# Will this change to a Trainium2 kernel pass its check?

The kernel runs 3 model parts in a row (starcoder3, gmlpb, pe) on the 8 cores of one Trainium2 chip. It is written with Tile and Bass and kept as a source tree under src/, which a build step joins into one file. The check builds it, runs it in the instruction-level simulator with the race detector on, and compares the outputs with a reference. The source before the change passes.

## The change

~~~diff
--- a/src/common/flip.py
+++ b/src/common/flip.py
@@ -13,4 +13,13 @@
     if on_act:
         return k.ACT.mark(k.act.activation(out, in_, ACT.Identity, bias=bias, scale=gain))
     return k.DVE.mark(k.dve.tensor_scalar(out, in_, gain, bias, OP.mult, OP.add))
+def turn_rows(k, own, n, blocks, ready, gain, bias, banks, on_act=False):
+    rows, bank = n.shape[0], banks.take(k.PE)
+    k.PE.wait(ready)
+    view, turned = flip(k, bank, [n[:, b, :] for b in blocks], k.mem["ident"][:], rows)
+    (k.ACT if on_act else k.DVE).wait(turned)
+    for i, b in enumerate(blocks):
+        point = affine_copy(k, on_act, own[:, i, :], view[:, i, :], gain(b), bias(b))
+    banks.free(point)
+    return point
 
--- a/src/common/spread.py
+++ /dev/null
@@ -1,11 +0,0 @@
-from src.common.flip import affine_copy, flip
-def turn_rows(k, own, n, blocks, ready, gain, bias, banks, on_act=False):
-    rows, bank = n.shape[0], banks.take(k.PE)
-    k.PE.wait(ready)
-    view, turned = flip(k, bank, [n[:, b, :] for b in blocks], k.mem["ident"][:], rows)
-    (k.ACT if on_act else k.DVE).wait(turned)
-    for i, b in enumerate(blocks):
-        point = affine_copy(k, on_act, own[:, i, :], view[:, i, :], gain(b), bias(b))
-    banks.free(point)
-    return point
-
--- a/src/gmlpb/rows.py
+++ b/src/gmlpb/rows.py
@@ -1,8 +1,8 @@
 from src.common.collect import add_parts
+from src.common.flip import turn_rows
 from src.common.kern import OP
 from src.common.norm_rows import center_scale, row_stats
 from src.common.order import Ring, section
-from src.common.spread import turn_rows
 from src.gmlpb.config import KT, ROWS, TILES
 def stats(k, b, x):
     with section(k, f"gm_rowstats{b}"):
--- a/src/pe/attend.py
+++ b/src/pe/attend.py
@@ -17,7 +17,7 @@
         bank=bank,
         last=head == HEADS - 1,
     )
-def run(k):
+def run(k, extra):
     m = k.mem
     weights, turned = Ring([f"pe_p{i}" for i in range(3)]), Ring([f"pe_pT{i}" for i in range(3)])
     att, banks = Attention(k, Ring([0, 1]), weights, turned, Ring([2, 3]), m["small"]), Ring([6, 7])
@@ -28,7 +28,8 @@
         parts.group(f"pe_part{t}", m[f"pe_part{t}"][:, cols], pairs, mixed[t])
     def pieces(i):
         t, one = divmod(i - HEADS - 1, HEADS)
-        return [lambda mixed: project(t, one, mixed)] if 0 <= t < TILES else []
+        others = [lambda mixed, work=extra.pop(0): work(banks)] if extra else []
+        return others + ([lambda mixed: project(t, one, mixed)] if 0 <= t < TILES else [])
     def mixed_out(t):
         return m["pe_mix"][:, P * t : P * t + P], k.bank(OUT[t % 2])[:, 0:P]
     def everything():
--- a/src/pe/layer.py
+++ b/src/pe/layer.py
@@ -17,28 +17,27 @@
     y1 = Output(k, "y1", lambda t: m["gm_y"][16 * t : 16 * t + 16, :], 512, k.outs[1][:, :], range(4))
     halves = [m[f"pe_out{j}"] for j in range(COLS)]
     y2 = LastOutput(k, halves, lambda t, cols: m[f"pe_y{cols.start // 512}"][16 * t : 16 * t + 16, :], k.outs[2], range(TILES))
-    with meeting(k, [m["pe_h"][:], *k.rest.buffers(range(3, 5)), y1.all[:]]) as meet:
+    with meeting(k, [m["pe_h"][:], y1.all[:]]) as meet:
         rows.collect(k, 1, lambda: m["gm_x"][:], "gm_y")
         enter.stats(k)
         enter.norm(k)
         meet.gather_turned(m["pe_h"][:], m["pe_h_own"])
-        k.rest.send(meet, range(3, 5))
         y1.send(meet)
-    k.stream.hold(["pe_h"])
-    late_loads(k)
     enter.tables(k)
     for one in (*before, y1):
         one.write()
     k.rest.fill("pe_h")
     qkv.run(k)
     k.rest.fill("pe_qkv")
+    late_loads(k)
     recv = [m[f"pe_recv{t}"][:] for t in range(TILES)]
     high = [k.rest.output(range(2)), k.rest.output(range(2, 5))]
-    with meeting(k, recv + [m["pe_h2"][:], high[0].all[:]]) as meet:
-        high[0].send(meet)
-        attend.run(k)
+    with meeting(k, recv + [m["pe_h2"][:], high[0].all[:], *k.rest.buffers(range(3, 5))]) as meet:
+        k.rest.send(meet, range(3, 5))
+        attend.run(k, k.rest.pieces(2))
         send_parts(k, meet)
         k.rest.fill("pe_parts")
+        high[0].send(meet)
         with section(k, "pe_mid"):
             sums, turns = Ring([0, 1]), Ring([2, 3])
             ready = owned.collect_attention(k, sums)
--- a/src/pe/owned.py
+++ b/src/pe/owned.py
@@ -1,7 +1,7 @@
 from src.common.collect import add_parts
+from src.common.flip import turn_rows
 from src.common.kern import OP
 from src.common.norm_rows import center_scale, row_stats
-from src.common.spread import turn_rows
 from src.pe.config import COLS, KT, ROWS, TILES
 def collect_piece(k, which, j, out, before, banks):
     m, bank, cols = k.mem, banks.take(k.PE), slice(512 * j, 512 * j + 512)
--- a/src/pe/plan.py
+++ b/src/pe/plan.py
@@ -22,11 +22,12 @@
     at("pe_k", [128, TOKENS], BF16, s + 768, ("pe_in", "pe_att"))
     at("pe_v", [128, TILES, 128], BF16, s + 1536, ("pe_in", "pe_att"))
     for i in range(3):
-        at(f"pe_raw{i}", [128, TOKENS], BF16, s + 2304 + 768 * i, ("pe_in", "pe_in"))
+        at(f"pe_raw{i}", [128, TOKENS], BF16, s + 7680 + 768 * i, ("pe_in", "pe_in"))
         at(f"pe_p{i}", [128, TOKENS], BF16, s + 7680 + 768 * i, ("pe_att", "pe_att"))
         at(f"pe_pT{i}", [128, TOKENS], BF16, s + 9984 + 768 * i, ("pe_att", "pe_att"))
     for i in range(4):
-        at(f"pe_turn{i}", [128, TOKENS], BF16, s + 4608 + 768 * i, ("pe_in", "pe_in"))
+        turn = s + 9984 + 768 * i if i < 3 else places["mix"] + 768
+        at(f"pe_turn{i}", [128, TOKENS], BF16, turn, ("pe_in", "pe_in"))
     at("pe_mix", [128, TOKENS], BF16, places["mix"], ("pe_att", "pe_att"))
     for t in range(TILES):
         at(f"pe_part{t}", [128, WIDTH], BF16, RA + 12800 + 2048 * t, ("pe_att", "pe_mlp"))
--- a/src/schedule.py
+++ b/src/schedule.py
@@ -15,8 +15,8 @@
     k.stream, k.side_stream = Stream(k, "sp", k.sp, 12), Stream(k, "act", k.act, 5)
     with k.tc.manual_schedule():
         program(k)
-GAPS = {"upA": 2, "low": 3, "gm_norm": 1, "gm_h": 3, "gm_stats": 3, "gm_parts": 3}
-GAPS |= {"pe_h": 3, "pe_qkv": 2, "pe_parts": 1, "pe_h2": 4}
+GAPS = {"upA": 2, "low": 3, "gm_norm": 1, "gm_h": 2, "gm_stats": 2, "gm_parts": 2}
+GAPS |= {"pe_h": 4, "pe_qkv": 2, "pe_parts": 3, "pe_h2": 5}
 def program(k):
     k.rest = Rest(k, GAPS)
     setup.matrices(k)
--- a/src/starcoder3/layer.py
+++ b/src/starcoder3/layer.py
@@ -36,7 +36,6 @@
     for c in (A, B):
         residual.add_bias(k, c, "b_o")
     q.run(k)
-    k.stream.send([loads.w_down(k, b) for b in range(3)])
 def attention(k):
     m, woven = k.mem, attend.Woven(k)
     outs = [m[f"sc_recv{t}"][:] for t in range(TILES)] + [m[f"sc_h2{c.name}{half}"][:] for c in (A, B) for half in range(2)]
@@ -49,6 +48,8 @@
         woven.extra = [lambda mixed, j=j: sum_piece(mixed, j) for j in range(COLS)]
         woven.run("sc_att2", 1)
         attend.send(k, meet, [2])
+        k.stream.hold(["sc_recv2"])
+        k.stream.send([loads.w_down(k, b) for b in range(3)])
         woven.run("sc_att3", 2)
         residual.norm(k, A)
         woven.run("sc_att4", 1)
--- a/src/starcoder3/ln1.py
+++ b/src/starcoder3/ln1.py
@@ -1,7 +1,7 @@
+from src.common.flip import turn_rows
 from src.common.norm_rows import center_scale, row_stats
 from src.common.order import Ring, section
 from src.common.setup import turn_vectors
-from src.common.spread import turn_rows
 from src.starcoder3.config import GROUPS, KT, P, SCALE, TILES, TOKENS
 def run(k):
     m = k.mem
--- a/src/starcoder3/plan.py
+++ b/src/starcoder3/plan.py
@@ -19,7 +19,7 @@
         at(f"sc_h2A{h}", [128, 8, HALF, A.rows], BF16, RA + 6400 * h, ("sc_collectA", "sc_upA"))
         at(f"sc_h2B{h}", [128, 8, HALF, B.rows], BF16, RA + 12800 + 9216 * h, ("sc_collectA", "sc_upB"))
     at("sc_hidA", [128, UP_BLOCKS, 256], BF16, places["att"], ("sc_upA", "gm_1"))
-    at("sc_hidB", [128, UP_BLOCKS, 384], BF16, places["att"] + 3072, ("sc_upA", "gm_1"))
+    at("sc_hidB", [128, UP_BLOCKS, 384], BF16, places["att"] + 3072, ("sc_upA", "pe_in"))
     at("sc_n2A", [A.rows, WIDTH], BF16, RB, ("sc_collectA", "sc_collectA"))
     at("sc_n2B", [48, WIDTH], BF16, RB + SLOT, ("sc_collectA", "sc_upA"))
     for t in range(TILES):
--- a/src/starcoder3/residual.py
+++ b/src/starcoder3/residual.py
@@ -1,8 +1,8 @@
 from src.common.collect import add_parts
+from src.common.flip import turn_rows
 from src.common.kern import OP
 from src.common.norm_rows import center_scale, inverse_root
 from src.common.order import Ring, section
-from src.common.spread import turn_rows
 from src.starcoder3.config import HALF, KT, WIDTH
 def add_bias(k, chunk, name):
     x1, row = k.mem[f"sc_x1{chunk.name}"], k.ins["starcoder3_" + name][:].unsqueeze(0)
--- a/src/starcoder3/rest.py
+++ b/src/starcoder3/rest.py
@@ -38,6 +38,10 @@
                 down.high_rows(k, (A, B)[i // PIECES], 1 + i % PIECES, banks, i % 2)
             banks.over(k)
         self.summed = steps.stop
+    def pieces(self, n):
+        steps = range(self.summed, self.summed + n)
+        self.summed = steps.stop
+        return [lambda banks, i=i: down.high_rows(self.k, (A, B)[i // PIECES], 1 + i % PIECES, banks, True) for i in steps]
     def output(self, tiles):
         k = self.k
         chunk = A if tiles.start < B.first else B
~~~

## Review

The diff moves pe_raw and pe_turn, lets sc_hidB live until pe_in, and shifts high_rows pieces into attend.run. This look searches src for these tiles, the rest pieces and the holds. Which files place, read or write them?

~~~text
$ grep -rnE 'pe_raw|pe_turn|sc_hid|high_rows|k\.rest|late_loads|\.hold\(|w_down|places\[|turn_rows|pe_in"' src
src/starcoder3/down.py:5:    hid, at = m[f"sc_hid{chunk.name}"], P * (t - chunk.first)
src/starcoder3/down.py:22:def high_rows(k, chunk, j, banks, on_act):
src/starcoder3/layer.py:32:    k.stream.hold(["sc_h3"])
src/starcoder3/layer.py:39:    k.stream.send([loads.w_down(k, b) for b in range(3)])
src/starcoder3/layer.py:73:    k.stream.hold(["sc_recv4"])
src/starcoder3/layer.py:74:    k.stream.send([loads.w_down(k, b) for b in range(3, UP_BLOCKS)])
src/starcoder3/layer.py:98:        k.rest.fill("upA")
src/starcoder3/layer.py:104:        k.rest.fill("low")
src/starcoder3/plan.py:16:        at(f"sc_h2A_own{h}", [128, HALF, A.rows], BF16, places["bias0"] + 2048 + 768 * h, ("sc_collectA", "sc_upA"))
src/starcoder3/plan.py:17:        own = places["end"] + 3200 if h else places["h2own"] + 2560
src/starcoder3/plan.py:21:    at("sc_hidA", [128, UP_BLOCKS, 256], BF16, places["att"], ("sc_upA", "gm_1"))
src/starcoder3/plan.py:22:    at("sc_hidB", [128, UP_BLOCKS, 384], BF16, places["att"] + 3072, ("sc_upA", "gm_1"))
src/starcoder3/plan.py:30:        at(f"sc_high_part{t}", [128, 512 * (COLS - 1)], BF16, RB + SLOT * t + 1024, ("gm_0", "pe_in"))
src/starcoder3/plan.py:32:    at("sc_affine", [128, 4, KT], F32, places["end"] + 2560, ("start", "sc_upA"))
src/starcoder3/plan.py:33:    at("vec_rows1", [128, 128], BF16, places["end"] + 2944, ("start", "sc_upA"))
src/starcoder3/plan.py:35:    at("sc_y0", [ROWS, 512], BF16, places["end"], ("gm_0", "end"))
src/starcoder3/plan.py:63:    s = places["att"]
src/starcoder3/plan.py:73:    at("sc_mix", [128, HEADS, TOKENS], BF16, places["mix"], ("sc_att", "sc_collectA"))
src/starcoder3/plan.py:74:    at("sc_cos", [128, TOKENS], BF16, places["h2own"], ("start", "sc_q"))
src/starcoder3/plan.py:75:    at("sc_sin", [128, TOKENS], BF16, places["h2own"] + 1280, ("start", "sc_q"))
src/starcoder3/rest.py:38:                down.high_rows(k, (A, B)[i // PIECES], 1 + i % PIECES, banks, i % 2)
src/starcoder3/up.py:14:        hid = m[f"sc_hid{chunk.name}"][:, b, :]
src/starcoder3/loads.py:31:def w_down(k, b):
src/starcoder3/loads.py:32:    return whole(k, f"sc_wdown{b}", k.ins["starcoder3_w_down"][P * b : P * b + P, :])
src/starcoder3/ln1.py:4:from src.common.spread import turn_rows
src/starcoder3/ln1.py:18:            point = turn_rows(k, own, view, range(first, first + blocks), scaled, gain, bias, banks, on_act=g in (1, 3))
src/starcoder3/residual.py:5:from src.common.spread import turn_rows
src/starcoder3/residual.py:38:        points.append(turn_rows(k, piece, view, blocks, ready, gain, bias, banks, i == 1))
src/pe/owned.py:4:from src.common.spread import turn_rows
src/pe/owned.py:27:        point = turn_rows(k, own, n, blocks, scaled[g], gain, bias, turns)
src/pe/layer.py:10:def late_loads(k):
src/pe/layer.py:20:    with meeting(k, [m["pe_h"][:], *k.rest.buffers(range(3, 5)), y1.all[:]]) as meet:
src/pe/layer.py:25:        k.rest.send(meet, range(3, 5))
src/pe/layer.py:27:    k.stream.hold(["pe_h"])
src/pe/layer.py:28:    late_loads(k)
src/pe/layer.py:32:    k.rest.fill("pe_h")
src/pe/layer.py:34:    k.rest.fill("pe_qkv")
src/pe/layer.py:36:    high = [k.rest.output(range(2)), k.rest.output(range(2, 5))]
src/pe/layer.py:41:        k.rest.fill("pe_parts")
src/pe/layer.py:49:        k.rest.fill("pe_h2")
(79 lines in all)
~~~

The 40 lines shown of 79 give sc_hidB at src/starcoder3/plan.py:22 ending in gm_1, sc_high_part at line 30 ending in pe_in, and high_rows called at src/starcoder3/rest.py:38. The diff adds a method pieces to that file; src/pe/layer.py calls it with 2 and hands the result to attend.run. How many steps does each fill sum, and which banks and chunk does each take?

~~~text
$ cat -n src/starcoder3/rest.py | sed -n '1,75p'
1	from src.common.order import Ring, section
2	from src.common.parts import Parts
3	from src.common.root import Output
4	from src.starcoder3 import down
5	from src.starcoder3.config import A, B, COLS, TILES
6	PIECES = COLS - 1
7	class Rest:
8	    def __init__(self, k, gaps):
9	        self.k, self.gaps, self.made, self.sent, self.summed, self.turn = k, gaps, 0, 0, 0, 0
10	    def fill(self, gap):
11	        n = self.gaps[gap]
12	        if not n:
13	            return
14	        k, groups = self.k, range(self.made, min(self.made + n, PIECES * TILES))
15	        if not groups:
16	            return self.sums(n)
17	        self.turn += 1
18	        with section(k, f"sc_rest{self.turn}"):
19	            parts = Parts(k, Ring([6, 7]), ("act",))
20	            for g in groups:
21	                down.group(k, parts, g // PIECES, 1 + g % PIECES)
22	            parts.banks.over(k)
23	        self.made = groups.stop
24	    def buffers(self, tiles):
25	        return [self.k.mem[f"sc_high_recv{t}"][:] for t in tiles]
26	    def send(self, meet, tiles):
27	        assert tiles.stop * PIECES <= self.made
28	        down.send(self.k, meet, "high", tiles)
29	        self.sent = tiles.stop
30	    def sums(self, n):
31	        k, last = self.k, PIECES if self.sent < TILES else 2 * PIECES
32	        steps = range(self.summed, min(self.summed + n, last))
33	        if not steps or self.sent < A.n:
34	            return
35	        with section(k, f"sc_sums{self.summed}"):
36	            banks = Ring([6, 7])
37	            for i in steps:
38	                down.high_rows(k, (A, B)[i // PIECES], 1 + i % PIECES, banks, i % 2)
39	            banks.over(k)
40	        self.summed = steps.stop
41	    def output(self, tiles):
42	        k = self.k
43	        chunk = A if tiles.start < B.first else B
44	        def rows(t):
45	            first = 16 * (t - chunk.first)
46	            return k.mem[f"sc_x1{chunk.name}"][first : first + 16, :]
47	        out = k.outs[0][128 * tiles.start : 128 * tiles.stop, 512:]
48	        return Output(k, f"y0_high{tiles.start}", rows, 512 * COLS, out, tiles, 512)
~~~

The 40 lines shown of 79 also point to src/starcoder3/down.py:5, where sc_hid is taken by chunk, and line 22, where high_rows is defined. Which tiles does high_rows read and write, and which does the code above it?

~~~text
$ cat -n src/starcoder3/down.py | sed -n '1,60p'
1	from src.common.collect import add_parts, shifted
2	from src.starcoder3.config import A, B, CHUNKS, COLS, P, ROWS, UP_BLOCKS
3	def group(k, parts, t, j, ready=None):
4	    m, chunk = k.mem, A if t < B.first else B
5	    hid, at = m[f"sc_hid{chunk.name}"], P * (t - chunk.first)
6	    pairs = [(hid[:, b, at : at + P], m[f"sc_wdown{b}"][:, 512 * j : 512 * j + 512]) for b in range(UP_BLOCKS)]
7	    if j == 0:
8	        parts.group(f"sc_low_part{t}", m[f"sc_low_part{t}"][:], pairs, ready)
9	    else:
10	        out = m[f"sc_high_part{t}"][:, 512 * (j - 1) : 512 * j]
11	        parts.group(f"sc_high_part{t}", out, pairs, ready)
12	def send(k, meet, which, tiles):
13	    for t in tiles:
14	        meet.scatter_rows(k.mem[f"sc_{which}_recv{t}"][:], k.mem[f"sc_{which}_part{t}"][:])
15	def low_rows(k, bank):
16	    m, cols = k.mem, slice(0, 512)
17	    received = [m[f"sc_low_recv{t}"][:] for t in range(5)]
18	    residual = [(shifted(k, c.rows, 16 * c.first, ROWS), m[f"sc_x1{c.name}"][:, cols]) for c in CHUNKS]
19	    psum, summed = add_parts(k, bank, received, ROWS, residual)
20	    k.DVE.wait(summed)
21	    return k.DVE.mark(k.dve.tensor_copy(m["sc_y0"][:], psum))
22	def high_rows(k, chunk, j, banks, on_act):
23	    m, rows, cols, bank = k.mem, chunk.rows, slice(512 * j, 512 * j + 512), banks.take(k.PE)
24	    x1 = m[f"sc_x1{chunk.name}"]
25	    received = [m[f"sc_high_recv{t}"][:, 512 * (j - 1) : 512 * j] for t in chunk.tiles]
26	    residual = m["ident"][0:rows, 0:rows], x1[:, cols]
27	    psum, summed = add_parts(k, bank, received, rows, [residual])
28	    line, copy = (k.ACT, k.act.copy) if on_act else (k.DVE, k.dve.tensor_copy)
29	    line.wait(summed)
30	    point = line.mark(copy(x1[:, cols], psum))
31	    banks.free(point)
32	    return point
33	assert COLS == 6
~~~

The same 40 lines put sc_hidA, sc_hidB and sc_high_part at src/starcoder3/plan.py:21-30, with life spans given by pairs of names. What bytes do these tiles cover, and what else lies at places att and mix?

~~~text
$ cat -n src/starcoder3/plan.py | sed -n '1,80p'
1	from src.common.kern import BF16, F32
2	from src.starcoder3.config import A, B, CHUNKS, COLS, GROUPS, HALF, HEADS, KT, ROWS, TILES, TOKENS, UP_BLOCKS, WIDTH
3	SLOT = 6144
4	RA, RB, RC, RD, RE, RF, S = 0, 31232, 61952, 92672, 129536, 147968, 166400
5	def place(k, s):
6	    at = k.mem.place
7	    weights(at)
8	    first_norm(at)
9	    for i, c in enumerate(CHUNKS):
10	        at(f"sc_x1{c.name}", [c.rows, WIDTH], BF16, s + 6144 * i, ("start", "end"))
11	    s += 12288
12	    at("sc_bias_kv", [1, 512], BF16, s, ("start", "sc_kv"))
13	    places = {"bias0": s, "att": s + 4096, "mix": s + 16640, "h2own": s + 20480, "end": s + 24320}
14	    attention(at, places)
15	    for h in range(2):
16	        at(f"sc_h2A_own{h}", [128, HALF, A.rows], BF16, places["bias0"] + 2048 + 768 * h, ("sc_collectA", "sc_upA"))
17	        own = places["end"] + 3200 if h else places["h2own"] + 2560
18	        at(f"sc_h2B_own{h}", [128, HALF, B.rows], BF16, own, ("sc_collectA", "sc_upA"))
19	        at(f"sc_h2A{h}", [128, 8, HALF, A.rows], BF16, RA + 6400 * h, ("sc_collectA", "sc_upA"))
20	        at(f"sc_h2B{h}", [128, 8, HALF, B.rows], BF16, RA + 12800 + 9216 * h, ("sc_collectA", "sc_upB"))
21	    at("sc_hidA", [128, UP_BLOCKS, 256], BF16, places["att"], ("sc_upA", "gm_1"))
22	    at("sc_hidB", [128, UP_BLOCKS, 384], BF16, places["att"] + 3072, ("sc_upA", "gm_1"))
23	    at("sc_n2A", [A.rows, WIDTH], BF16, RB, ("sc_collectA", "sc_collectA"))
24	    at("sc_n2B", [48, WIDTH], BF16, RB + SLOT, ("sc_collectA", "sc_upA"))
25	    for t in range(TILES):
26	        at(f"sc_part{t}", [128, WIDTH], BF16, RB + SLOT * t, ("sc_att", "sc_att" if t < 2 else "sc_collectA"))
27	        at(f"sc_recv{t}", [128, WIDTH], BF16, RC + SLOT * t, ("sc_att", "sc_collectA"))
28	        at(f"sc_low_part{t}", [128, 512], BF16, RB + SLOT * t, ("sc_upB", "gm_0"))
29	        at(f"sc_low_recv{t}", [128, 512], BF16, RC + SLOT * t, ("sc_upA", "gm_0"))
30	        at(f"sc_high_part{t}", [128, 512 * (COLS - 1)], BF16, RB + SLOT * t + 1024, ("gm_0", "pe_in"))
31	        at(f"sc_high_recv{t}", [128, 512 * (COLS - 1)], BF16, RD + 5120 * t, ("gm_0", "end"))
32	    at("sc_affine", [128, 4, KT], F32, places["end"] + 2560, ("start", "sc_upA"))
33	    at("vec_rows1", [128, 128], BF16, places["end"] + 2944, ("start", "sc_upA"))
34	    at("sc_affine_raw", [128, 4, KT], BF16, RC + 4 * SLOT + 1280, ("start", "sc_ln1"))
35	    at("sc_y0", [ROWS, 512], BF16, places["end"], ("gm_0", "end"))
36	    return places
37	def weights(at):
38	    for g in range(4):
39	        at(f"sc_wk{g}", [128, 6, 256], BF16, RB + SLOT * g, ("start", "sc_kv"))
40	        at(f"sc_wv{g}", [128, 6, 256], BF16, RB + SLOT * g + 3072, ("start", "sc_kv"))
41	        at(f"sc_wq{g}", [128, 6, 384], BF16, RE + 4608 * g, ("start", "sc_q"))
42	        at(f"sc_wup{g}", [128, 6, 768], BF16, RD + 9216 * g, ("start", "sc_upB"))
43	    for h in range(HEADS):
44	        at(f"sc_wo{h}", [128, WIDTH], BF16, RF + SLOT * h, ("start", "sc_collectA"))
45	    for b in range(UP_BLOCKS):
46	        base, first = (RE, "sc_att") if b < 3 else (RF, "sc_upA")
47	        at(f"sc_wdown{b}", [128, WIDTH], BF16, base + SLOT * (b % 3), (first, "gm_1"))
48	def first_norm(at):
49	    at("sc_x", [ROWS, WIDTH], BF16, RC, ("start", "sc_ln1"))
50	    at("sc_n", [ROWS, WIDTH], BF16, RC + SLOT, ("start", "sc_ln1"))
51	    own, all_ = RC + 2 * SLOT, RA
52	    for g, n in enumerate(GROUPS):
53	        at(f"sc_h_own{g}", [128, n, ROWS], BF16, own, ("start", "sc_kv"))
54	        at(f"sc_h{g}", [128, 8, n, ROWS], BF16, all_ + 256 * (g == 3), ("start", "sc_q"))
55	        own, all_ = own + 160 * n, all_ + 1280 * n
56	    at("sc_k_rows", [ROWS, 256], BF16, RC + 2 * SLOT + 3840, ("start", "sc_kv"))
57	    at("sc_k_dup", [128, 8, ROWS], BF16, RC + 2 * SLOT + 4352, ("start", "sc_kv"))
58	    at("sc_v_dup", [ROWS, 8, 128], BF16, RC + 3 * SLOT, ("start", "sc_kv"))
59	    at("sc_rot_raw", [128, 2, TILES, 64], BF16, RC + 3 * SLOT + 2048, ("start", "sc_ln1"))
60	    at("vec_rows0", [128, 128], BF16, RC + 3 * SLOT + 4608, ("start", "sc_q"))
61	    at("sc_k_raw", [128, 8, ROWS], BF16, RC + 4 * SLOT, ("start", "sc_q"))
62	def attention(at, places):
63	    s = places["att"]
64	    at("sc_q", [128, HEADS, TOKENS], BF16, s, ("sc_q", "sc_att"))
65	    at("sc_kT", [128, TOKENS], BF16, s + 3840, ("sc_q", "sc_att"))
66	    at("sc_v", [128, TILES, 128], BF16, s + 5120, ("sc_kv", "sc_att"))
67	    for i in range(3):
68	        at(f"sc_p{i}", [128, 512], BF16, s + 6400 + 1024 * i, ("sc_att", "sc_att"))
69	        at(f"sc_pT{i}", [128, 512], BF16, s + 9472 + 1024 * i, ("sc_att", "sc_att"))
70	        at(f"sc_raw{i}", [128, 384], BF16, s + 6400 + 768 * i, ("sc_q", "sc_q"))
71	    for i in range(4):
72	        at(f"sc_turn{i}", [128, 384], BF16, s + 8704 + 768 * i, ("sc_q", "sc_q"))
73	    at("sc_mix", [128, HEADS, TOKENS], BF16, places["mix"], ("sc_att", "sc_collectA"))
74	    at("sc_cos", [128, TOKENS], BF16, places["h2own"], ("start", "sc_q"))
75	    at("sc_sin", [128, TOKENS], BF16, places["h2own"] + 1280, ("start", "sc_q"))
~~~

The diff changes src/pe/plan.py, moving pe_raw to s + 7680 and pe_turn to s + 9984 and places mix + 768. What is s, which tiles lie between, and which names end each life?

~~~text
$ cat -n src/pe/plan.py | sed -n '1,70p'
1	from src.common.kern import BF16, F32
2	from src.pe.config import COLS, KT, ROWS, TILES, TOKENS, UP_BLOCKS, WIDTH
3	from src.starcoder3.plan import RA, RC, RD, RE, RF, SLOT
4	def place(k, places):
5	    at, s = k.mem.place, places["att"]
6	    at("pe_wqkv", [128, KT, 384], BF16, RC, ("gm_1", "pe_in"))
7	    at("pe_wo", [128, 1, WIDTH], BF16, RC + 2 * SLOT, ("gm_1", "pe_att"))
8	    at("pe_wup", [128, KT, 512], BF16, RE + 8192, ("pe_in", "pe_mlp"))
9	    at("pe_wdown", [128, UP_BLOCKS, WIDTH], BF16, RF, ("pe_in", "pe_mlp"))
10	    at("pe_scales", [ROWS, 2, WIDTH], BF16, RF + 8192, ("pe_in", "pe_mlp"))
11	    at("pe_bias", [33, WIDTH], BF16, RC + 2 * SLOT + 2048, ("gm_1", "pe_mlp"))
12	    at("pe_rot_raw", [128, 2, TILES, 32], BF16, RC + 2 * SLOT + 4096, ("gm_1", "pe_in"))
13	    at("pe_rot_wide", [128, 2, TILES, 128], BF16, RC + 2 * SLOT + 4480, ("gm_1", "pe_in"))
14	    at("pe_cos", [128, TOKENS], BF16, RC + 4 * SLOT, ("gm_1", "pe_in"))
15	    at("pe_sin", [128, TOKENS], BF16, RC + 4 * SLOT + 1024, ("gm_1", "pe_in"))
16	    at("pe_n", [ROWS, 512], BF16, places["h2own"], ("pe_in", "pe_in"))
17	    at("pe_h_own", [128, KT, ROWS], BF16, places["h2own"] + 1024, ("pe_in", "pe_in"))
18	    at("pe_h2_own", [128, KT, ROWS], BF16, places["h2own"] + 1792, ("pe_mid", "pe_mid"))
19	    at("pe_h", [128, 8, KT, ROWS], BF16, RA, ("pe_in", "pe_in"))
20	    at("pe_h2", [128, 8, KT, ROWS], BF16, RA + 6144, ("pe_mid", "pe_mlp"))
21	    at("pe_q", [128, TOKENS], BF16, s, ("pe_in", "pe_att"))
22	    at("pe_k", [128, TOKENS], BF16, s + 768, ("pe_in", "pe_att"))
23	    at("pe_v", [128, TILES, 128], BF16, s + 1536, ("pe_in", "pe_att"))
24	    for i in range(3):
25	        at(f"pe_raw{i}", [128, TOKENS], BF16, s + 2304 + 768 * i, ("pe_in", "pe_in"))
26	        at(f"pe_p{i}", [128, TOKENS], BF16, s + 7680 + 768 * i, ("pe_att", "pe_att"))
27	        at(f"pe_pT{i}", [128, TOKENS], BF16, s + 9984 + 768 * i, ("pe_att", "pe_att"))
28	    for i in range(4):
29	        at(f"pe_turn{i}", [128, TOKENS], BF16, s + 4608 + 768 * i, ("pe_in", "pe_in"))
30	    at("pe_mix", [128, TOKENS], BF16, places["mix"], ("pe_att", "pe_att"))
31	    for t in range(TILES):
32	        at(f"pe_part{t}", [128, WIDTH], BF16, RA + 12800 + 2048 * t, ("pe_att", "pe_mlp"))
33	        at(f"pe_recv{t}", [128, WIDTH], BF16, RA + 18944 + 2048 * t, ("pe_att", "pe_mlp"))
34	    at("pe_x4", [ROWS, WIDTH], F32, RA + 25088, ("pe_mid", "pe_mlp"))
35	    at("pe_t", [ROWS, WIDTH], F32, RD + 25600, ("pe_mid", "pe_mlp"))
36	    at("pe_n2", [ROWS, WIDTH], BF16, RD + 29696, ("pe_mid", "pe_mid"))
37	    at("pe_hid", [128, UP_BLOCKS, TOKENS], BF16, places["mix"] + 768, ("pe_mlp", "pe_mlp"))
38	    for j in range(COLS):
39	        at(f"pe_y{j}", [ROWS, 512], BF16, RD + 31744 + 1024 * j, ("pe_mlp", "end"))
40	        at(f"pe_out{j}", [128, TILES, 512], BF16, RA + 3072 * j, ("pe_mlp", "end"))
41	    assert COLS == 2
~~~

src/starcoder3/rest.py:14-23 makes groups until PIECES * TILES and only then sums, and src/starcoder3/plan.py:45-47 ends sc_wdown in gm_1 while src/pe/plan.py:8-10 places pe_wup, pe_wdown and pe_scales in the same regions. In src/pe/layer.py from the diff, what do late_loads start, and which statements order them and the sends?

~~~text
$ cat -n src/pe/layer.py | sed -n '1,70p'
1	from src.common.exchange import meeting
2	from src.common.order import Ring, section
3	from src.common.parts import Parts
4	from src.common.root import LastOutput, Output
5	from src.gmlpb import rows
6	from src.pe import attend, enter, loads, mlp, owned, qkv
7	from src.pe.config import COLS, TILES
8	def early_loads(k):
9	    k.stream.send([loads.tables(k), loads.w_qkv(k), loads.weights(k, "o"), loads.biases(k)])
10	def late_loads(k):
11	    k.stream.send([loads.scales(k), loads.weights(k, "up"), loads.weights(k, "down")])
12	def send_parts(k, meet):
13	    for t in range(TILES):
14	        meet.scatter_rows(k.mem[f"pe_recv{t}"][:], k.mem[f"pe_part{t}"][:])
15	def run(k, before):
16	    m = k.mem
17	    y1 = Output(k, "y1", lambda t: m["gm_y"][16 * t : 16 * t + 16, :], 512, k.outs[1][:, :], range(4))
18	    halves = [m[f"pe_out{j}"] for j in range(COLS)]
19	    y2 = LastOutput(k, halves, lambda t, cols: m[f"pe_y{cols.start // 512}"][16 * t : 16 * t + 16, :], k.outs[2], range(TILES))
20	    with meeting(k, [m["pe_h"][:], *k.rest.buffers(range(3, 5)), y1.all[:]]) as meet:
21	        rows.collect(k, 1, lambda: m["gm_x"][:], "gm_y")
22	        enter.stats(k)
23	        enter.norm(k)
24	        meet.gather_turned(m["pe_h"][:], m["pe_h_own"])
25	        k.rest.send(meet, range(3, 5))
26	        y1.send(meet)
27	    k.stream.hold(["pe_h"])
28	    late_loads(k)
29	    enter.tables(k)
30	    for one in (*before, y1):
31	        one.write()
32	    k.rest.fill("pe_h")
33	    qkv.run(k)
34	    k.rest.fill("pe_qkv")
35	    recv = [m[f"pe_recv{t}"][:] for t in range(TILES)]
36	    high = [k.rest.output(range(2)), k.rest.output(range(2, 5))]
37	    with meeting(k, recv + [m["pe_h2"][:], high[0].all[:]]) as meet:
38	        high[0].send(meet)
39	        attend.run(k)
40	        send_parts(k, meet)
41	        k.rest.fill("pe_parts")
42	        with section(k, "pe_mid"):
43	            sums, turns = Ring([0, 1]), Ring([2, 3])
44	            ready = owned.collect_attention(k, sums)
45	            owned.norm(k, ready, turns)
46	            sums.over(k)
47	            turns.over(k)
48	        meet.gather_turned(m["pe_h2"][:], m["pe_h2_own"])
49	        k.rest.fill("pe_h2")
50	    with meeting(k, recv + [high[1].all[:]] + [half[:] for half in halves]) as meet:
51	        high[1].send(meet)
52	        with section(k, "pe_mlp"):
53	            banks, parts = Ring([0, 1, 2, 3]), Parts(k, Ring([4, 5, 6, 7]))
54	            ready = mlp.up(k, banks)
55	            mlp.down(k, parts, ready[-1])
56	            banks.over(k)
57	            parts.banks.over(k)
58	        send_parts(k, meet)
59	        for one in high:
60	            one.write()
61	        for j in range(COLS):
62	            with section(k, f"pe_end{j}"):
63	                x4 = m["pe_x4"][:, 512 * j : 512 * j + 512]
64	                k.over(owned.collect_piece(k, 1, j, m[f"pe_y{j}"][:], x4, Ring([j])), f"pe_y{j}")
65	            y2.send(meet, j)
66	    for j in range(COLS):
67	        y2.write(j)
~~~

src/starcoder3/rest.py:11-14 takes group counts from the gaps, so the diff's smaller gm counts decide how many groups remain for pe_h and pe_qkv. Where are the fills, sends, holds and meetings of all three layers, and where are the functions behind them defined?

~~~text
$ grep -rnE '\.rest\.|GAPS|rest\.fill|\.hold\(|def (hold|send|meeting|section|place|free|over|take|gather_turned|scatter_rows|whole|add_parts|group|late_loads)|with meeting|\.send\(' src
src/starcoder3/down.py:3:def group(k, parts, t, j, ready=None):
src/starcoder3/down.py:12:def send(k, meet, which, tiles):
src/starcoder3/config.py:21:def group_of(groups):
src/starcoder3/layer.py:14:    k.stream.send([loads.rows(k)])
src/starcoder3/layer.py:15:    k.side_stream.send([loads.affine(k), loads.vectors(k), loads.rotation(k), loads.bias_kv(k)])
src/starcoder3/layer.py:16:    k.stream.send([load for g in range(4) for load in loads.w_kv(k, g)] + [loads.w_q(k, g) for g in range(4)])
src/starcoder3/layer.py:20:    k.stream.send([(name, dmas)] + gm_loads.biases(k))
src/starcoder3/layer.py:23:    with meeting(k, [m[f"sc_h{g}"][:] for g in range(4)] + [m["sc_k_raw"][:], m["sc_v"][:]]) as meet:
src/starcoder3/layer.py:27:        ln1.send(k, meet)
src/starcoder3/layer.py:29:        kv.send(k, meet)
src/starcoder3/layer.py:32:    k.stream.hold(["sc_h3"])
src/starcoder3/layer.py:33:    k.stream.send(loads.residual(k))
src/starcoder3/layer.py:34:    k.stream.send([loads.w_o(k, h) for h in range(3)] + [loads.w_up(k, g) for g in range(4)])
src/starcoder3/layer.py:39:    k.stream.send([loads.w_down(k, b) for b in range(3)])
src/starcoder3/layer.py:43:    with meeting(k, outs) as meet:
src/starcoder3/layer.py:45:        attend.send(k, meet, [0, 1])
src/starcoder3/layer.py:51:        attend.send(k, meet, [2])
src/starcoder3/layer.py:64:        attend.send(k, meet, range(3, TILES))
src/starcoder3/layer.py:73:    k.stream.hold(["sc_recv4"])
src/starcoder3/layer.py:74:    k.stream.send([loads.w_down(k, b) for b in range(3, UP_BLOCKS)])
src/starcoder3/layer.py:91:    down.send(k, meet, "low", tiles)
src/starcoder3/layer.py:94:    with meeting(k, [m[f"sc_low_recv{t}"][:] for t in range(TILES)]) as meet:
src/starcoder3/layer.py:98:        k.rest.fill("upA")
src/starcoder3/layer.py:104:        k.rest.fill("low")
src/starcoder3/kv.py:28:def send(k, meet):
src/starcoder3/q.py:5:def group(k, pair, g):
src/starcoder3/plan.py:5:def place(k, s):
src/starcoder3/rest.py:26:    def send(self, meet, tiles):
src/starcoder3/rest.py:28:        down.send(self.k, meet, "high", tiles)
src/starcoder3/loads.py:5:def whole(k, name, source):
src/starcoder3/attend.py:46:def send(k, meet, tiles):
src/starcoder3/ln1.py:28:def send(k, meet):
src/pe/layer.py:9:    k.stream.send([loads.tables(k), loads.w_qkv(k), loads.weights(k, "o"), loads.biases(k)])
src/pe/layer.py:10:def late_loads(k):
src/pe/layer.py:11:    k.stream.send([loads.scales(k), loads.weights(k, "up"), loads.weights(k, "down")])
src/pe/layer.py:12:def send_parts(k, meet):
src/pe/layer.py:20:    with meeting(k, [m["pe_h"][:], *k.rest.buffers(range(3, 5)), y1.all[:]]) as meet:
src/pe/layer.py:25:        k.rest.send(meet, range(3, 5))
src/pe/layer.py:26:        y1.send(meet)
src/pe/layer.py:27:    k.stream.hold(["pe_h"])
(83 lines in all)
~~~

The listing of src/pe/layer.py shows the meeting of pe_h2 and fill(\"pe_h2\") at src/pe/layer.py:37-49, but the gm fills fell outside the 40 lines. Hazards: 25 groups or a send's assert short, late_loads over sc_wdown, pe_raw and pe_turn over live bytes, high_recv without a wait, banks 6 and 7. Where do src/gmlpb fills, sends and tile lives stand?

~~~text
$ grep -rnE 'k\.rest|with meeting|[( ]at\(|places|stream|def run|for .* in range|^RA|import R|gap' src/gmlpb
src/gmlpb/layer.py:6:from src.gmlpb.config import ROWS, TILES
src/gmlpb/layer.py:13:    for b in range(2):
src/gmlpb/layer.py:14:        k.stream.send(loads.w_in(k, b) + loads.w_out(k, b) + [loads.positions(k, b)])
src/gmlpb/layer.py:15:    k.stream.send(loads.late_biases(k))
src/gmlpb/layer.py:18:    return [m[f"gm_h{b}"][:], m[f"gm_allstats{b}"][:]] + [m[f"gm_recv{b}{t}"][:] for t in range(TILES)]
src/gmlpb/layer.py:22:    k.rest.fill("gm_norm")
src/gmlpb/layer.py:25:    k.rest.fill("gm_h")
src/gmlpb/layer.py:31:    k.rest.fill("gm_stats")
src/gmlpb/layer.py:36:    for t in range(TILES):
src/gmlpb/layer.py:38:    k.rest.fill("gm_parts")
src/gmlpb/layer.py:39:def run(k):
src/gmlpb/layer.py:42:    outs = buffers(k, 0) + buffers(k, 1) + k.rest.buffers(range(3)) + [low.all[:]]
src/gmlpb/layer.py:43:    with meeting(k, outs) as meet:
src/gmlpb/layer.py:47:        block(k, 1, lambda: m["gm_x"][:], meet, lambda: k.rest.send(meet, range(3)))
src/gmlpb/rows.py:4:from src.common.order import Ring, section
src/gmlpb/rows.py:23:        received = [m[f"gm_recv{b}{t}"][:] for t in range(TILES)]
src/gmlpb/plan.py:3:from src.starcoder3.plan import RA, RB, RC, RD, SLOT
src/gmlpb/plan.py:4:def place(k, places):
src/gmlpb/plan.py:5:    at, end = k.mem.place, places["end"]
src/gmlpb/plan.py:6:    for b in range(2):
src/gmlpb/plan.py:9:        at(f"gm_wg{b}", [128, KT, OWN], BF16, slot, ("sc_upA", last))
src/gmlpb/plan.py:10:        at(f"gm_wv{b}", [128, KT, OWN], BF16, slot + 1536, ("sc_upA", last))
src/gmlpb/plan.py:11:        at(f"gm_wout{b}0", [128, 512], BF16, slot + 3072, ("sc_upA", last))
src/gmlpb/plan.py:12:        at(f"gm_wout{b}1", [64, 512], BF16, slot + 4096, ("sc_upA", last))
src/gmlpb/plan.py:13:        at(f"gm_wposT{b}", [128, TILES, 512], BF16, wide, ("sc_upA", last))
src/gmlpb/plan.py:14:        at(f"gm_c{b}1", [64, 512], BF16, wide + 4096, ("sc_upA", last))
src/gmlpb/plan.py:15:        at(f"gm_c{b}0", [128, 512], BF16, small + 1024 * b, ("sc_upA", last))
src/gmlpb/plan.py:16:        at(f"gm_rowsum{b}", [1, 512], BF16, small + 2048 + 1024 * b, ("sc_upA", "gm_1"))
src/gmlpb/plan.py:17:        at(f"gm_wpos{b}", [128, TILES, 512], BF16, RB + SLOT * (3 + b) + 1024, ("sc_upA", "sc_upB"))
src/gmlpb/plan.py:18:    for b in range(2):
src/gmlpb/plan.py:19:        at(f"gm_bg{b}", [1, OWN], BF16, end + 1024 + 384 * b, ("start", "gm_1"))
src/gmlpb/plan.py:20:        at(f"gm_bs{b}", [1, OWN], BF16, end + 1792 + 384 * b, ("start", "gm_1"))
src/gmlpb/plan.py:21:        at(f"gm_bo{b}", [1, 512], BF16, places["bias0"] + 1024 * b, ("sc_upA", "gm_1"))
src/gmlpb/plan.py:22:        at(f"gm_wperm{b}", [128, TILES, 512], BF16, RB + SLOT * (0 if b == 0 else 2) + 1024, ("sc_upA", "sc_upB"))
src/gmlpb/plan.py:23:        at(f"gm_bp{b}", [1, 512], BF16, RB + SLOT * (3 + b) + 5120, ("sc_upA", "sc_upB"))
src/gmlpb/plan.py:25:    at("gm_h0", [128, KT, 8, ROWS], BF16, low, ("gm_0", "gm_1"))
src/gmlpb/plan.py:26:    at("gm_h1", [128, KT, 8, ROWS], BF16, RD + 25600, ("gm_0", "gm_1"))
src/gmlpb/plan.py:27:    at("gm_v", [128, TILES, OWN], BF16, low + 4096, ("gm_0", "gm_1"))
src/gmlpb/plan.py:28:    at("gm_n", [128, TILES, OWN], BF16, low + 5632, ("gm_0", "gm_1"))
src/gmlpb/plan.py:29:    at("gm_u0", [128, 512], BF16, low + 7168, ("gm_0", "gm_1"))
(73 lines in all)
~~~

src/starcoder3/plan.py:6 places tiles through k.mem.place with pairs of names for their lives, and src/pe/layer.py:27 holds the stream; neither is defined in printed lines. Which file of src/common defines place, Stream, hold, over, section, Ring and meeting, and at what lines?

~~~text
$ grep -rnE '^class |def (place|hold|send|over|__getitem__|section|take|free|meeting|__enter__|__exit__|check|wait|mark|run|add_parts|scatter_rows|group|load|close|write)\b' src/common
src/common/parts.py:1:class Parts:
src/common/parts.py:6:    def group(self, name, out, pairs, ready=None):
src/common/kern.py:9:class Kern:
src/common/kern.py:25:    def over(self, points, *names):
src/common/arena.py:5:class Placed:
src/common/arena.py:8:    def __getitem__(self, key):
src/common/arena.py:11:class Arena:
src/common/arena.py:17:    def place(self, name, shape, dtype, offset, life):
src/common/arena.py:26:    def __getitem__(self, name):
src/common/stream.py:1:class Stream:
src/common/stream.py:6:    def hold(self, names):
src/common/stream.py:13:    def send(self, loads):
src/common/order.py:2:class Line:
src/common/order.py:6:    def mark(self, instruction):
src/common/order.py:10:    def wait(self, *points):
src/common/order.py:18:class Ring:
src/common/order.py:21:    def take(self, writer):
src/common/order.py:26:    def free(self, points, at=None):
src/common/order.py:28:    def over(self, k):
src/common/order.py:33:def section(k, name):
src/common/setup.py:6:def place(k, offset):
src/common/weave.py:26:def run(k, name, att, banks, iterations, it):
src/common/root.py:2:class Output:
src/common/root.py:6:    def send(self, meet):
src/common/root.py:9:    def write(self):
src/common/root.py:12:class LastOutput:
src/common/root.py:15:    def send(self, meet, i):
src/common/root.py:20:    def write(self, i):
src/common/rope.py:2:class Rotation:
src/common/vectors.py:2:class Vectors:
src/common/collect.py:5:def add_parts(k, bank, received, rows, extra):
src/common/attention.py:3:class Tile:
src/common/attention.py:7:class Attention:
src/common/attention.py:52:    def over(self):
src/common/exchange.py:5:class Meeting:
src/common/exchange.py:33:    def scatter_rows(self, received, parts):
src/common/exchange.py:36:def meeting(k, outs, stream=None, n=None):
~~~

The grep put the four gm fills at src/gmlpb/layer.py:22-38 and the send of tiles 0 to 2 as a callback at line 47; the 40 lines cut the rest of src/gmlpb/plan.py. Where does block call that callback, and have 15 groups been made by then under the smaller counts?

~~~text
$ cat -n src/gmlpb/layer.py | sed -n '1,60p'
1	from src.common.exchange import meeting
2	from src.common.order import section
3	from src.common.root import Output
4	from src.common.setup import turn_vectors, warm
5	from src.gmlpb import features, loads, rows
6	from src.gmlpb.config import ROWS, TILES
7	from src.pe import layer as pe_layer
8	from src.pe.config import SCALE
9	def vectors(k):
10	    with section(k, "gm_vectors"):
11	        turn_vectors(k, 1, 5, scaled=[("pe_b_q", SCALE)])
12	def weights(k):
13	    for b in range(2):
14	        k.stream.send(loads.w_in(k, b) + loads.w_out(k, b) + [loads.positions(k, b)])
15	    k.stream.send(loads.late_biases(k))
16	def buffers(k, b):
17	    m = k.mem
18	    return [m[f"gm_h{b}"][:], m[f"gm_allstats{b}"][:]] + [m[f"gm_recv{b}{t}"][:] for t in range(TILES)]
19	def block(k, b, x, meet, late):
20	    m = k.mem
21	    rows.stats(k, b, x)
22	    k.rest.fill("gm_norm")
23	    rows.turn(k, b, x)
24	    meet.gather(m[f"gm_h{b}"][:], m["gm_h_own"][:], "R q b t -> S q b R t")
25	    k.rest.fill("gm_h")
26	    features.gates(k, b)
27	    stats, all_ = m["gm_stats"][:].rearrange("p t s -> p (t s)"), m[f"gm_allstats{b}"][:]
28	    meet.gather(all_.rearrange("p c t s -> p c (t s)"), stats, "R p f -> S p R f")
29	    late()
30	    features.values(k, b)
31	    k.rest.fill("gm_stats")
32	    warm(k, 6, f"mix{b}")
33	    features.normalize(k, b)
34	    features.mix(k, b)
35	    features.output(k, b)
36	    for t in range(TILES):
37	        meet.scatter_rows(m[f"gm_recv{b}{t}"][:], m[f"gm_part{t}"][:])
38	    k.rest.fill("gm_parts")
39	def run(k):
40	    m = k.mem
41	    low = Output(k, "y0_low", lambda t: m["sc_y0"][16 * t : 16 * t + 16, :], 512, k.outs[0][:, 0:512], range(5))
42	    outs = buffers(k, 0) + buffers(k, 1) + k.rest.buffers(range(3)) + [low.all[:]]
43	    with meeting(k, outs) as meet:
44	        block(k, 0, lambda: m["sc_y0"][0:ROWS, :], meet, lambda: low.send(meet))
45	        pe_layer.early_loads(k)
46	        rows.collect(k, 0, lambda: m["sc_y0"][0:ROWS, :], "gm_x")
47	        block(k, 1, lambda: m["gm_x"][:], meet, lambda: k.rest.send(meet, range(3)))
48	    return low
~~~

The fourth grep showed Arena.place at src/common/arena.py:17 and its lookup at line 26. sc_wdown keeps the end gm_1, though pe_wup and pe_wdown start in pe_in over the same regions and groups now read sc_wdown after pe_h. How does Arena use the life names?

~~~text
$ cat -n src/common/arena.py | sed -n '1,75p'
1	import math
2	from concourse import mybir
3	from src.stages import WHEN
4	SLAB = 207 * 1024
5	class Placed:
6	    def __init__(self, name, handle, touch):
7	        self.name, self.handle, self.touch, self.shape = name, handle, touch, handle.shape
8	    def __getitem__(self, key):
9	        self.touch(self.name, self.handle)
10	        return self.handle[key]
11	class Arena:
12	    def __init__(self, nc, touch):
13	        self.nc, self.touch = nc, touch
14	        self.base = -(-nc.sbuf_base // 32) * 32
15	        nc.alloc_sbuf_tensor("arena", [128, SLAB], mybir.dt.uint8)
16	        self.placed, self.tensors = [], {}
17	    def place(self, name, shape, dtype, offset, life):
18	        size, life = math.prod(shape[1:]) * mybir.dt.size(dtype), (WHEN[life[0]], WHEN[life[1]])
19	        assert offset % 32 == 0 and offset + size <= SLAB, (name, offset, size)
20	        for other, at, length, lives in self.placed:
21	            apart = at + length <= offset or offset + size <= at or lives[1] < life[0] or life[1] < lives[0]
22	            assert apart, f"{name} {offset, size, life} meets {other} {at, length, lives}"
23	        self.placed.append((name, offset, size, life))
24	        handle = self.nc.alloc_sbuf_tensor_at(name, list(shape), dtype, offset=self.base + offset)
25	        self.tensors[name] = Placed(name, handle, self.touch)
26	    def __getitem__(self, name):
27	        return self.tensors[name]
~~~

The same grep put Stream.hold at src/common/stream.py:6 and Stream.send at line 13; the change drops the hold on pe_h and adds one on sc_recv2. What do hold and send wait for, and what orders a load with earlier readers of its bytes?

~~~text
$ cat -n src/common/stream.py | sed -n '1,45p'
1	class Stream:
2	    def __init__(self, k, name, engine, depth):
3	        self.k, self.name, self.engine, self.turn = k, name, engine, 0
4	        self.held = k.tc.alloc_semaphore(f"{name}_held")
5	        self.ring = [k.tc.alloc_semaphore(f"{name}{i}") for i in range(depth)]
6	    def hold(self, names):
7	        done = {}
8	        with self.k.tc.tile_critical(name=f"{self.name}_hold{self.turn}", done=done):
9	            tensors = [self.k.mem[x][:] for x in names]
10	            self.engine.keepalive_nop([self.engine.lower_ap(x) for x in tensors])
11	            self.engine.nop().then_inc(self.held, 1)
12	            done[(self.held, 1)] = tensors
13	    def send(self, loads):
14	        assert len(loads) <= len(self.ring)
15	        done = {}
16	        with self.k.tc.tile_critical(name=f"{self.name}_{self.turn}", done=done):
17	            for name, dmas, *sources in loads:
18	                sem = self.ring[self.turn % len(self.ring)]
19	                self.turn += 1
20	                for out, in_ in dmas:
21	                    self.engine.dma_start(out=out, in_=in_).then_inc(sem, 16)
22	                done[(sem, 16 * len(dmas))] = [self.k.mem[x][:] for x in (name, *sources)]
~~~

The printed lines show that the callback at src/gmlpb/layer.py:29 follows both gm_norm and gm_h, that Arena.place asserts separation in bytes or in life without releasing tiles, and that Stream.send has no explicit wait. Still open are the cut lines of src/gmlpb/plan.py, Tile's own ordering, the meeting and the weave. Does the check pass the changed kernel?

## Verdict

1. The change defers down groups of the high columns, sends and sums, and moves late_loads after pe_qkv. Groups: 2+3 before gm, 1+2+2+2=7 in gm_0, so 12; gm_norm and gm_h of block 1 give 15 before late() at src/gmlpb/layer.py:29, as src/starcoder3/rest.py:27 asks for tiles 0-2. Then 2+2 give 19, and pe_h 4 and pe_qkv 2 give 25 before the send of tiles 3-4.
2. Late groups use sc_hidB at att+3072 to att+7680 (src/starcoder3/plan.py:22, 6*384*2 bytes, with six blocks likely from lines 21 and 46-47). pe_raw now starts at s+7680, pe_turn0-2 at s+9984; pe_q, pe_k and pe_v lie over sc_hidA, whose ten groups are made earlier.
3. sc_wdown keeps its end at gm_1, but src/common/arena.py:17-25 uses lives only for a placement assert. late_loads, formerly after hold, now follow pe_qkv; Tile likely orders them by bytes. Open, low.
4. Sums: pieces 0 and 1 in attend, 2-4 in pe_parts before high[0].send, 5-9 in pe_h2. high_recv3-4 is read inside its meeting, as pe_recv likely is already. Meeting and weave code is open.
5. The sc_recv2 hold follows that tile's send, so likely no cycle. The weightiest risk, unread gm tiles under moved pe_turn, likely ends by gm_1. It likely passes.

Forecast: passes.

## The check

~~~text
tile_stack_starcoder3_gmlpb_pe.py: 50 modules, 1762 lines
Relative error of output 0 in the simulator: 5.283e-03
Relative error of output 1 in the simulator: 7.853e-03
Relative error of output 2 in the simulator: 8.304e-03
1 passed
~~~

## What the pass rests on

The check passed with three output errors below 0.01, but does not show why. The likely keystone is src/pe/plan.py placing pe_raw off sc_hidB, since pe_qkv makes its last two groups after qkv.run. Which code writes pe_raw1 and pe_raw2 before that fill, and in which stages do gm_1, pe_in and pe_att stand?

~~~text
$ grep -rnE 'pe_raw|pe_turn|_raw\{|_turn\{|WHEN|"pe_att"|def touch' src
src/stages.py:3:WHEN = {name: i for i, name in enumerate(STAGES)}
src/starcoder3/q.py:21:        raws, banks = Ring([f"sc_raw{i}" for i in range(3)]), Ring([6, 7])
src/starcoder3/q.py:22:        rotation = Rotation(k, "half_turn", raws, [f"sc_turn{i}" for i in range(4)], banks)
src/starcoder3/plan.py:70:        at(f"sc_raw{i}", [128, 384], BF16, s + 6400 + 768 * i, ("sc_q", "sc_q"))
src/starcoder3/plan.py:72:        at(f"sc_turn{i}", [128, 384], BF16, s + 8704 + 768 * i, ("sc_q", "sc_q"))
src/starcoder3/residual.py:43:        with section(k, f"sc_turn{name}{half}"):
src/pe/plan.py:7:    at("pe_wo", [128, 1, WIDTH], BF16, RC + 2 * SLOT, ("gm_1", "pe_att"))
src/pe/plan.py:21:    at("pe_q", [128, TOKENS], BF16, s, ("pe_in", "pe_att"))
src/pe/plan.py:22:    at("pe_k", [128, TOKENS], BF16, s + 768, ("pe_in", "pe_att"))
src/pe/plan.py:23:    at("pe_v", [128, TILES, 128], BF16, s + 1536, ("pe_in", "pe_att"))
src/pe/plan.py:25:        at(f"pe_raw{i}", [128, TOKENS], BF16, s + 7680 + 768 * i, ("pe_in", "pe_in"))
src/pe/plan.py:26:        at(f"pe_p{i}", [128, TOKENS], BF16, s + 7680 + 768 * i, ("pe_att", "pe_att"))
src/pe/plan.py:27:        at(f"pe_pT{i}", [128, TOKENS], BF16, s + 9984 + 768 * i, ("pe_att", "pe_att"))
src/pe/plan.py:30:        at(f"pe_turn{i}", [128, TOKENS], BF16, turn, ("pe_in", "pe_in"))
src/pe/plan.py:31:    at("pe_mix", [128, TOKENS], BF16, places["mix"], ("pe_att", "pe_att"))
src/pe/plan.py:33:        at(f"pe_part{t}", [128, WIDTH], BF16, RA + 12800 + 2048 * t, ("pe_att", "pe_mlp"))
src/pe/plan.py:34:        at(f"pe_recv{t}", [128, WIDTH], BF16, RA + 18944 + 2048 * t, ("pe_att", "pe_mlp"))
src/pe/attend.py:42:    run_woven(k, "pe_att", att, banks, HEADS * TILES + 2, everything())
src/pe/qkv.py:17:        raws, banks = Ring([f"pe_raw{i}" for i in range(3)]), Ring([3, 4])
src/pe/qkv.py:18:        rotation = Rotation(k, "pair_turn", raws, [f"pe_turn{i}" for i in range(4)], banks)
src/common/kern.py:22:    def touch(self, name, tensor):
src/common/arena.py:3:from src.stages import WHEN
src/common/arena.py:18:        size, life = math.prod(shape[1:]) * mybir.dt.size(dtype), (WHEN[life[0]], WHEN[life[1]])
src/gmlpb/rows.py:13:    with section(k, f"gm_turn{b}"):
~~~

src/pe/layer.py:33-34 runs qkv before the pe_qkv fill, and the diff moves the pe_raw and pe_turn tiles. In src/pe/qkv.py, which pe_raw and pe_turn tiles are handed out, and how many projections use them?

~~~text
$ cat -n src/pe/qkv.py | sed -n '1,60p'
1	from src.common.flip import flip
2	from src.common.kern import ACT
3	from src.common.order import Ring, section
4	from src.common.rope import Rotation
5	from src.common.rows import by_tile, natural
6	from src.pe.config import KT, P, SCALE, TILES, TOKENS
7	def product(k, which):
8	    h, w = k.mem["pe_h"], k.mem["pe_wqkv"]
9	    out = k.bank(which)[:, 0:TOKENS]
10	    for kt in range(KT):
11	        moving = natural(h[:, :, kt, :], 0, TILES)
12	        last = k.pe.matmul(by_tile(out), w[:, kt, P * which : P * which + P], moving, start=kt == 0, stop=kt == KT - 1)
13	    return out, k.PE.mark(last)
14	def run(k):
15	    m = k.mem
16	    with section(k, "pe_qkv"):
17	        raws, banks = Ring([f"pe_raw{i}" for i in range(3)]), Ring([3, 4])
18	        rotation = Rotation(k, "pair_turn", raws, [f"pe_turn{i}" for i in range(4)], banks)
19	        cos, sin, begun = m["pe_cos"][:], m["pe_sin"][:], []
20	        for which, (name, scale) in enumerate((("q", SCALE), ("k", 1.0))):
21	            psum, ready = product(k, which)
22	            raw, point = rotation.start(psum, ready, k.vec(f"pe_b_{name}"), scale)
23	            k.over(point, which)
24	            begun.append((name, raw, raws.at, point))
25	            if which:
26	                psum, ready = product(k, 2)
27	                value = m[raws.take(k.ACT)]
28	                k.ACT.wait(ready)
29	                copied = k.ACT.mark(k.act.activation(value[:], psum, ACT.Identity, bias=k.vec("pe_b_v"), scale=1.0))
30	                k.over(copied, 2)
31	        for name, raw, at, point in begun:
32	            raws.at = at
33	            rotation.finish(m[f"pe_{name}"][:], raw, point, cos, sin)
34	        k.PE.wait(copied)
35	        view, turned = flip(k, 5, [value[:, P * i : P * i + P] for i in range(TILES)], m["ident"][:], P)
36	        k.ACT.wait(turned)
37	        k.over(k.ACT.mark(k.act.copy(m["pe_v"][:], view)), 5, "pe_v")
38	        banks.over(k)
~~~

The changed src/pe/plan.py should now give pe_raw at s + 7680 and pe_turn in two places. What are the exact changed lines, and where would one line return pe_raw over sc_hidB?

~~~text
$ cat -n src/pe/plan.py | sed -n '19,33p'
19	    at("pe_h", [128, 8, KT, ROWS], BF16, RA, ("pe_in", "pe_in"))
20	    at("pe_h2", [128, 8, KT, ROWS], BF16, RA + 6144, ("pe_mid", "pe_mlp"))
21	    at("pe_q", [128, TOKENS], BF16, s, ("pe_in", "pe_att"))
22	    at("pe_k", [128, TOKENS], BF16, s + 768, ("pe_in", "pe_att"))
23	    at("pe_v", [128, TILES, 128], BF16, s + 1536, ("pe_in", "pe_att"))
24	    for i in range(3):
25	        at(f"pe_raw{i}", [128, TOKENS], BF16, s + 7680 + 768 * i, ("pe_in", "pe_in"))
26	        at(f"pe_p{i}", [128, TOKENS], BF16, s + 7680 + 768 * i, ("pe_att", "pe_att"))
27	        at(f"pe_pT{i}", [128, TOKENS], BF16, s + 9984 + 768 * i, ("pe_att", "pe_att"))
28	    for i in range(4):
29	        turn = s + 9984 + 768 * i if i < 3 else places["mix"] + 768
30	        at(f"pe_turn{i}", [128, TOKENS], BF16, turn, ("pe_in", "pe_in"))
31	    at("pe_mix", [128, TOKENS], BF16, places["mix"], ("pe_att", "pe_att"))
32	    for t in range(TILES):
33	        at(f"pe_part{t}", [128, WIDTH], BF16, RA + 12800 + 2048 * t, ("pe_att", "pe_mlp"))
~~~

The lines show pe_raw at s + 7680 in the changed src/pe/plan.py:25, and src/pe/qkv.py:17-29 has a ring of three pe_raw tiles with a value tile taken from it; the order of stages was not printed. With pe_raw back at s + 2304, does the pe_qkv fill still find sc_hidB?

The pe_qkv fill makes groups 23 and 24 (tile 4) after qkv.run and reads sc_hidB, which begins at att + 3072. The move of pe_raw to s + 7680 keeps it off those bytes. Back at s + 2304 + 768 * i, pe_raw1 starts at s + 3072, on block 0 of sc_hidB, and pe_raw2 on block 1. The sc_hidB life returns to gm_1 so that the placement assert stays silent. The later matmuls should then find bytes last written through pe_raw.

~~~diff
--- a/src/pe/plan.py
+++ b/src/pe/plan.py
@@ -22,7 +22,7 @@
     at("pe_k", [128, TOKENS], BF16, s + 768, ("pe_in", "pe_att"))
     at("pe_v", [128, TILES, 128], BF16, s + 1536, ("pe_in", "pe_att"))
     for i in range(3):
-        at(f"pe_raw{i}", [128, TOKENS], BF16, s + 7680 + 768 * i, ("pe_in", "pe_in"))
+        at(f"pe_raw{i}", [128, TOKENS], BF16, s + 2304 + 768 * i, ("pe_in", "pe_in"))
         at(f"pe_p{i}", [128, TOKENS], BF16, s + 7680 + 768 * i, ("pe_att", "pe_att"))
         at(f"pe_pT{i}", [128, TOKENS], BF16, s + 9984 + 768 * i, ("pe_att", "pe_att"))
     for i in range(4):
--- a/src/starcoder3/plan.py
+++ b/src/starcoder3/plan.py
@@ -19,7 +19,7 @@
         at(f"sc_h2A{h}", [128, 8, HALF, A.rows], BF16, RA + 6400 * h, ("sc_collectA", "sc_upA"))
         at(f"sc_h2B{h}", [128, 8, HALF, B.rows], BF16, RA + 12800 + 9216 * h, ("sc_collectA", "sc_upB"))
     at("sc_hidA", [128, UP_BLOCKS, 256], BF16, places["att"], ("sc_upA", "gm_1"))
-    at("sc_hidB", [128, UP_BLOCKS, 384], BF16, places["att"] + 3072, ("sc_upA", "pe_in"))
+    at("sc_hidB", [128, UP_BLOCKS, 384], BF16, places["att"] + 3072, ("sc_upA", "gm_1"))
     at("sc_n2A", [A.rows, WIDTH], BF16, RB, ("sc_collectA", "sc_collectA"))
     at("sc_n2B", [48, WIDTH], BF16, RB + SLOT, ("sc_collectA", "sc_upA"))
     for t in range(TILES):
~~~

A bad read: the simulator reports a read of sc_hidB whose bytes were last written through pe_raw1 or pe_raw2, in a matmul of the pe_qkv fill, likely on every core.

~~~text
tile_stack_starcoder3_gmlpb_pe.py: 50 modules, 1762 lines
E   concourse.bass_interp.WorkerFailure: Worker process crashed during simulation: 1 (exit code 1), 2 (exit code 1), 3 (exit code 1), 4 (exit code 1), 5 (exit code 1), 6 (exit code 1), 7 (exit code 1), 8 (exit code 1)
E   Worker 1 raised RuntimeError: Attempt to read data for sbuf tensor timed_kernel/sc_hidB_180 (id: 91) accessed memory that's potentially conflicting with
E     - timed_kernel/pe_raw1_293 (debug: Some(OpDebugInfo(OpDebugInfoData { op_name: None, tensorizer_id: None, filename: Some("tile_stack_starcoder3_gmlpb_pe.py"), lineno: Some(31), bass_funcname: Some("common_arena__Arena.place"), kernel_name: Some("test_tile_stack_starcoder3_gmlpb_pe:timed_kernel"), 
E    [len(self.mem_ids) = 228]
E   caused by RuntimeError: in instruction I-7947: OpDebugInfo(OpDebugInfoData { op_name: None, tensorizer_id: None, filename: Some("tile_stack_starcoder3_gmlpb_pe.py"), lineno: Some(189), bass_funcname: Some("common_parts__Parts.group"), kernel_name: Some("test_tile_stack_starcoder3_gmlpb_pe:timed_kernel"), 
E   (The other workers' errors are in this exception's `raised`, and on stderr.)
1 failed
~~~

## Why

With the changed counts in src/schedule.py, the pe_qkv fill makes the last two of 25 groups after qkv.run, and they read sc_hidB. In src/pe/plan.py the change moves pe_raw from s + 2304, where pe_raw1 and pe_raw2 lie on sc_hidB, to s + 7680, where sc_hidB ends. The run with pe_raw put back, and the life of sc_hidB at gm_1, bears this out: worker 1 failed in Parts.group on a read of sc_hidB in conflict with pe_raw1. The runs do not isolate the moves of pe_turn, the sends, the sums or the holds.

In these versions the groups held where pe_raw lay off sc_hidB or was written after the last of them, and failed where pe_raw1 was written over sc_hidB with groups still to come.

Read before the verdict: src/starcoder3/rest.py:1-75, src/starcoder3/down.py:1-60, src/starcoder3/plan.py:1-80, src/pe/plan.py:1-70, src/pe/layer.py:1-70, src/gmlpb/layer.py:1-60, src/common/arena.py:1-75, src/common/stream.py:1-45.
